# Will this change to a Trainium2 kernel pass its check?

The kernel runs 3 model parts in a row (w2v, aftf, olmo1) on the 8 cores of one Trainium2 chip. It is written with Tile and Bass and kept as a source tree under src/, which a build step joins into one file. The check builds it, runs it in the instruction-level simulator with the race detector on, and compares the outputs with a reference. The source before the change passes.

## The change

~~~diff
--- a/src/common/columns.py
+++ b/src/common/columns.py
@@ -1,19 +1,23 @@
 from src.common.base import BF16, F32, P
+from src.common.stream import fetch
 class Columns:
     def __init__(self):
-        self.views, self.tiles = {}, {}
+        self.views, self.tiles, self.staged = {}, {}, {}
     def load(self, env, space, bank, group, names, queue):
-        nc = env.nc
         rows = {n: env.ins[n].shape[0] // P for n in names}
         total = sum(rows.values())
         assert total <= P, (group, total)
         turned = self.tiles[group] = env.hold.tile([P, total], F32, f"cols_{group}")
         stage = space.tile([total, P], BF16, f"rows_{group}")
-        at = 0
+        at, transfers = 0, []
         for n in names:
-            queue.dma_start(stage[at : at + rows[n], :], env.ins[n][:].rearrange("(r c) -> r c", c=P))
+            transfers.append((stage[at : at + rows[n], :], env.ins[n][:].rearrange("(r c) -> r c", c=P)))
             self.views[n] = turned[:, at : at + rows[n]]
             at += rows[n]
+        fetch(env, env.tc.alloc_semaphore(f"cols_{group}"), stage, transfers, queue)
+        self.staged[group] = (stage, turned, total, bank)
+    def turn(self, env, group):
+        nc, (stage, turned, total, bank) = env.nc, self.staged.pop(group)
         ps = env.arena.bank(bank, [P, total], BF16, f"turn_{group}")
         nc.tensor.transpose(ps[:], stage[:], env.consts.identity[:total, :total])
         nc.vector.tensor_copy(turned[:], ps[:])
--- a/src/common/mlp.py
+++ b/src/common/mlp.py
@@ -10,20 +10,24 @@
         loads.append(up[:, :, j * BLOCK : (j + 1) * BLOCK])
         loads.append(down[:, j * TILES : (j + 1) * TILES, :])
     return loads
-class GeluMlp:
+class Pass:
     LEAD = 2
-    def __init__(self, env, blocks, h, b_up, acc, ups, hids, release):
-        self.env, self.blocks, self.h, self.b_up, self.acc = env, blocks, h, b_up, acc
+    def __init__(self, env, blocks, h, b_up, acc, ups, hids, js=range(HID // BLOCK), cols=slice(None), release=True):
+        self.env, self.blocks, self.h, self.b_up, self.acc, self.cols = env, blocks, h, b_up, acc, cols
         self.ups, self.hids, self.release, self.at, self.open = ups, hids, release, 0, {}
+        self.tiles = [j * TILES + i for j in js for i in range(TILES)]
     def left(self):
-        return HID_TILES + self.LEAD - self.at
+        return len(self.tiles) + self.LEAD - self.at
     def step(self, count=1):
         for _ in range(min(count, self.left())):
-            if self.at < HID_TILES:
-                self._up(self.at)
+            if self.at < len(self.tiles):
+                self._up(self.tiles[self.at])
             if self.at >= self.LEAD:
-                self._down(self.at - self.LEAD)
+                self._down(self.tiles[self.at - self.LEAD])
             self.at += 1
+    def run(self):
+        self.step(self.left())
+        return self
     def _up(self, t):
         nc, (j, i), ps = self.env.nc, divmod(t, TILES), self.ups()
         w = self.blocks[2 * j].view
@@ -36,7 +40,8 @@
         w = self.blocks[2 * j + 1].view
         for m in range(KT):
             start = t == 0 and self.acc.opens_bank(m)
-            nc.tensor.matmul(self.acc[m], w[:, i, m * P : (m + 1) * P], hid[:], start=start, stop=t == HID_TILES - 1, skip_group_check=True)
+            out = self.acc[m][:, self.cols]
+            nc.tensor.matmul(out, w[:, i, m * P : (m + 1) * P], hid[:], start=start, stop=t == HID_TILES - 1, skip_group_check=True)
         if self.release and i == TILES - 1:
             self.blocks[2 * j].done()
             self.blocks[2 * j + 1].done()
--- a/src/common/stream.py
+++ b/src/common/stream.py
@@ -11,9 +11,14 @@
         return one
     def done(self):
         self.stream.release(self)
+def fetch(env, sem, tile, transfers, queue=None):
+    with env.tc.tile_critical(name="fetch", done={(sem, 16 * len(transfers)): [tile]}):
+        for dst, src in transfers:
+            (queue or env.nc.sync).dma_start(dst, src).then_inc(sem, 16)
 class Stream:
     def __init__(self, env, slots):
         self.env, self.slots, self.blocks, self.loaded, self.freed = env, slots, [], 0, 0
+        self.sems = [env.tc.alloc_semaphore(f"slot{i}") for i in range(SLOTS)]
     def plan(self, loads):
         new = [Block(self, src if isinstance(src, list) else [src]) for src in loads]
         self.blocks += new
@@ -25,8 +30,8 @@
             for src in block.srcs:
                 _, k, n = src.shape
                 block.views.append(slot[:, at : at + k * n].rearrange("p (k n) -> p k n", k=k))
-                self.env.nc.sync.dma_start(block.views[-1], src)
                 at += k * n
+            fetch(self.env, self.sems[self.loaded % SLOTS], slot, list(zip(block.views, block.srcs)))
             self.loaded += 1
     def release(self, block):
         block.over = True
--- /dev/null
+++ b/src/common/warm.py
@@ -0,0 +1,8 @@
+from src.common.base import BANK, F32, P
+def warm(env, bank, us):
+    mean = env.consts.mean[:]
+    moving = mean.unsqueeze(1).broadcast_to([P, BANK // P, P])
+    ps = env.arena.bank(bank, [P, BANK], F32, "warm_ps")
+    for _ in range(round(us / 0.265)):
+        env.nc.tensor.matmul(ps[:].rearrange("p (t c) -> p t c", c=P), mean, moving, start=True, stop=True)
+
--- a/src/schedule.py
+++ b/src/schedule.py
@@ -12,10 +12,11 @@
 from src.common.env import Env
 from src.common.exchange import session
 from src.common.lands import FirstLands, LastLands
-from src.common.mlp import GeluMlp
+from src.common.mlp import Pass
 from src.common.project import Accumulators
 from src.common.rows import to_rows
 from src.common.stream import SLOT, Stream
+from src.common.warm import warm
 from src.olmo1 import config as olmo1_config
 from src.olmo1 import entry, finish, glu
 from src.olmo1 import loads as olmo1_loads
@@ -23,13 +24,13 @@
 from src.w2v import loads as w2v_loads
 from src.w2v import output, own
 from src.w2v.attend import attend
-from src.w2v.config import NEXT, OWN, REST
+from src.w2v.config import FULL, NEXT, OWN, REST
 def run(tc, ins, outs):
     with ExitStack() as st:
         env = Env(tc, tc.nc, ins, outs)
         env.arena = Arena(st, tc)
         env.hold = env.arena.space("hold")
-        st.enter_context(tc.manual_schedule(engines={ENG.PE}))
+        st.enter_context(tc.manual_schedule(engines={ENG.PE, ENG.SP}))
         env.consts, env.cols = Consts(env), Columns()
         env.stream = Stream(env, env.arena.space("ring").turns(SLOTS, [P, SLOT], BF16, "slot"))
         plan = env.stream.plan
@@ -48,34 +49,43 @@
     nc, arena = env.nc, env.arena
     w2v, aftf, _ = weights
     side = arena.space("lands", skip=12 * 1024)
-    side_rows = env.hold
+    rows, held = env.hold, {}
     def first_columns():
-        env.cols.load(env, side_rows, 5, "w2v_first", w2v_config.FIRST_VECTORS, nc.scalar)
-    attend(env, first_columns, w2v, lands.mix)
-    env.cols.load(env, side_rows, 6, "w2v", w2v_config.VECTORS, nc.gpsimd)
-    env.cols.load(env, side_rows, 7, "rest", aftf_config.VECTORS + olmo1_config.VECTORS, nc.gpsimd)
-    near = Near(env, side)
+        env.cols.load(env, rows, 5, "w2v_first", w2v_config.FIRST_VECTORS, nc.scalar)
+    def more_loads():
+        env.cols.load(env, rows, 6, "w2v", w2v_config.VECTORS, nc.sync)
+        env.cols.load(env, rows, 7, "rest", aftf_config.VECTORS + olmo1_config.VECTORS, nc.sync)
+        held["near"] = Near(env, side)
+        held["rows"] = own.load_rows(env, side)
+    attend(env, first_columns, more_loads, w2v, lands.mix)
+    env.cols.turn(env, "w2v")
+    env.cols.turn(env, "rest")
+    near = held["near"]
     near.exponentials()
+    warm(env, 4, 2.5)
     near.turn()
     tail = arena.space("work")
     z = tail.tile([P, KT, OWN], F32, "w2v_z")
     h2 = tail.tile([P, KT, OWN], BF16, "w2v_h2")
     y = env.hold.tile([P, KT, OWN], BF16, "y0")
-    hids = [tail.turns(4, [P, c.stop - c.start], BF16, f"w2v_hid{i}") for i, c in enumerate((NEXT, REST))]
+    every = slice(0, OWN)
+    hids = {c.stop: tail.turns(4, [P, c.stop - c.start], BF16, f"w2v_hid{c.start}_{c.stop}") for c in (NEXT, REST)}
     scratch = tail.over()
     zb = scratch.tile([P, KT, OWN], BF16, "w2v_zb")
-    res = own.residual(env, scratch)
+    res = own.residual(env, scratch, *held["rows"])
+    warm(env, 4, 2.5)
     own.out_project(env, w2v.w_o, lands.mix, res, z, zb)
+    wide_hids = scratch.turns(4, [P, OWN], BF16, "w2v_hid")
     own.norm(env, scratch, z, zb, h2)
-    def mlp(cols, banks, hid, release):
-        n = cols.stop - cols.start
-        ups = arena.banks((0, 1, 2), [P, n], F32, "w2v_up_ps")
-        acc = Accumulators(env, banks, n, f"w2v_acc{n}_")
-        return GeluMlp(env, w2v.mlp, h2[:, :, cols], env.cols["w2v_b_up"], acc, ups, hid, release), acc
-    first, first_acc = mlp(NEXT, (6,), hids[0], False)
-    rest, rest_acc = mlp(REST, (5, 7), hids[1], True)
-    first.step(first.left())
-    output.add_up(env, first_acc, z, y, NEXT)
+    acc = Accumulators(env, (5, 6, 7), OWN, "w2v_acc")
+    def mlp(js, cols, hid, release):
+        ups = arena.banks((0, 1, 2), [P, cols.stop - cols.start], F32, "w2v_up_ps")
+        return Pass(env, w2v.mlp, h2[:, :, cols], env.cols["w2v_b_up"], acc, ups, hid, js, cols, release)
+    mlp(range(0, FULL), every, wide_hids, True).run()
+    own.add_bias(env, z)
+    mlp(range(FULL, 8), NEXT, hids[NEXT.stop], False).run()
+    rest = mlp(range(FULL, 8), REST, hids[REST.stop], True)
+    output.add_up(env, acc, z, y, NEXT)
     rows = tail.over()
     x = y[:, :, NEXT]
     a = tail.over()
@@ -86,7 +96,7 @@
     norm.mean()
     norm.variance(load, then=tables.GELU)
     aftf_own.gather_norm(env, norm, h, lands.h1)
-    rest.step(12)
+    rest.step(10)
     b = a.over()
     f = Features(env, b, aftf, lands.h1, near.turned)
     f.keys()
@@ -97,22 +107,23 @@
     rest.step(2)
     f.mix(mix[:])
     env.links.scatter([(lands.mix1[:], mix[:])], "R p (S a) -> S p R a")
-    rest.step(rest.left())
-    output.add_up(env, rest_acc, z, y, REST)
+    rest.run()
+    output.add_up(env, acc, z, y, REST)
     c = a.over()
     o = aftf_own.Own(env, c, x, aftf.w_o, lands.mix1)
     o.project()
     o.second_norm()
     acc = Accumulators(env, (6,), 64, "aftf_acc")
+    every = slice(0, 64)
     hid = c.turns(4, [P, 64], BF16, "aftf_hid")
     ups = arena.banks((0, 1, 2), [P, 64], F32, "aftf_up_ps")
-    m = GeluMlp(env, aftf.mlp, o.h, env.cols["aftf_b_mup"], acc, ups, hid, True)
+    m = Pass(env, aftf.mlp, o.h, env.cols["aftf_b_mup"], acc, ups, hid)
     m.step(4)
     rows = c.over()
     env.links.gather(output.send_next(env, rows, y, lands.y0) + output.send_rest(env, rows, y, lands.y0), "R t d -> S (R t) d")
-    m.step(m.left())
+    m.run()
     y1 = env.hold.tile([P, KT, 64], BF16, "y1")
-    output.add_up(env, acc, o.z, y1, slice(0, 64))
+    output.add_up(env, acc, o.z, y1, every)
     env.nc.scalar.dma_start(env.outs[0][:, :], lands.y0)
     return y1, rows
 def last_layer(env, weights, lands, y1, tail):
--- a/src/w2v/attend.py
+++ b/src/w2v/attend.py
@@ -1,6 +1,6 @@
 from src.common import tables
-from src.common.base import BF16, P
-from src.w2v.config import HEAD_ROWS, TAIL, TOKENS
+from src.common.base import BF16, CORES, P
+from src.w2v.config import OWN
 from src.w2v.entry import Entry
 from src.w2v.maxima import Maxima
 from src.w2v.mixing import Mixing
@@ -20,17 +20,20 @@
     *(("E", 1, 0, 3), ("E", 1, 0, 4), ("E", 1, 1, 0), ("S", 1, 0), ("E", 1, 1, 1), ("F", 1, 0), ("S", 1, 1), ("E", 1, 1, 2), ("F", 1, 1)),
     *(("E", 1, 1, 3), ("E", 1, 1, 4), ("S", 1, 2), ("S", 1, 3), ("F", 1, 2), ("S", 1, 4), ("F", 1, 3), ("F", 1, 4)),
 ]
-def attend(env, first_columns, weights, own):
+def attend(env, first_columns, more_loads, weights, own):
     tables.switch(env, tables.LOGEXP)
     work, ring = env.arena.space("work"), env.arena.space("ring", skip=env.arena.base_of_slot(8))
     entry = Entry(env, ring)
-    entry.load()
+    first_columns()
+    entry.load(0, 2)
+    env.stream.fill(1)
+    entry.load(2, 5)
     env.stream.fill(8)
-    first_columns()
+    env.cols.turn(env, "w2v_first")
     heads = Heads(env, work)
     proj = Projection(env, ring, weights.qkv, entry.h, heads)
     proj.fold()
-    mix = work.tile([P, TOKENS], BF16, "mix")
+    mix = work.tile([P, CORES, OWN], BF16, "mix")
     maxima = Maxima(env, work, heads)
     mixing = Mixing(env, work, heads, proj.bias[:, 2:3], mix)
     def step(*names):
@@ -51,13 +54,12 @@
     for name in PROJECT:
         step(name)
     weights.qkv.done()
+    more_loads()
     env.stream.fill(16)
     for name in MIX_FIRST:
         step(name)
     mixing.more_banks()
     for name in MIX_SECOND:
         step(name)
-    pattern = "R p (S a) -> S p R a"
-    pairs = [(own[:, :, TAIL:], mix[:, 0:HEAD_ROWS]), (own[:, :, 0:TAIL], mix[:, HEAD_ROWS:TOKENS])]
-    env.links.scatter(pairs, pattern)
+    env.links.scatter([(own[:], mix[:])], "R p S a -> S p R a")
 
--- a/src/w2v/config.py
+++ b/src/w2v/config.py
@@ -15,6 +15,7 @@
 REST = slice(0, TAIL + EVEN)
 NEXT = slice(TAIL + EVEN, OWN)
 HEAD_ROWS = 1024
+FULL = 4
 FIRST_VECTORS = ["w2v_g_a", "w2v_b_a", "w2v_b_q", "w2v_b_k", "w2v_b_v"]
 VECTORS = ["w2v_b_o", "w2v_g_m", "w2v_b_m", "w2v_b_up", "w2v_b_down"]
 
--- a/src/w2v/entry.py
+++ b/src/w2v/entry.py
@@ -1,5 +1,6 @@
 from src.common.base import ALU, BF16, D, KT, P
 from src.common.norm import RowStats
+from src.common.stream import fetch
 from src.w2v.config import EPS, TILES, TOKENS
 ON_POOL = (4, 6, 8)
 class Entry:
@@ -10,10 +11,10 @@
         self.h = space.tile([P, KT, TOKENS], BF16, "h_all")
         self.stats, self.columns = RowStats(env, space, 2, 3), {}
         self.turned = env.arena.banks((0, 1), [P, KT, P], BF16, "turned")
-    def load(self):
+    def load(self, first, last):
         x = self.env.ins["w2v_x"][:, :].rearrange("(i t p) d -> i p t d", p=P, t=2)
-        for i, tile in enumerate(self.x):
-            self.env.nc.sync.dma_start(tile[:], x[i])
+        for i, tile in list(enumerate(self.x))[first:last]:
+            fetch(self.env, self.env.tc.alloc_semaphore(f"x_rows{i}"), tile, [(tile[:], x[i])])
     def turn(self, t):
         nc, x = self.env.nc, self.x[t // 2][:, t % 2, :]
         if t % 2 == 0:
--- a/src/w2v/mixing.py
+++ b/src/w2v/mixing.py
@@ -1,5 +1,5 @@
-from src.common.base import ACT, ALU, BANK, BF16, F32, P
-from src.w2v.config import CHUNKS, E, HEAD_ROWS, HEADS, SCALE, SEG, SEG_TILES, SEGS
+from src.common.base import ACT, ALU, BANK, BF16, CORES, F32, P
+from src.w2v.config import CHUNKS, E, HEADS, SCALE, SEG, SEG_TILES, SEGS, TAIL
 class Mixing:
     def __init__(self, env, space, heads, bias, mix):
         self.env, self.heads, self.bias, self.mix = env, heads, bias, mix
@@ -35,10 +35,13 @@
     def turn(self, s, i):
         nc, rows, tp = self.env.nc, self.open.pop((s, i)), self.turn_ps()
         nc.tensor.transpose(tp[:], rows[:].rearrange("p h e -> p (h e)"), self.env.consts.identity[:])
-        col = s * SEG + i * P
-        dst, src = self.mix[:, col : col + P], tp[:]
-        if col < HEAD_ROWS:
-            dst = dst.rearrange("p (two t) -> p two t", two=2)
-            src = src.rearrange("p (t two) -> p two t", two=2)
+        t = s * SEG_TILES + i
+        if t < CORES:
+            dst = self.mix[:, t, TAIL:].rearrange("p (two t) -> p two t", two=2)
+            src = tp[:].rearrange("p (t two) -> p two t", two=2)
+        else:
+            first = (t - CORES) * (P // TAIL)
+            dst = self.mix[:, first : first + P // TAIL, 0:TAIL]
+            src = tp[:].rearrange("p (o t) -> p o t", t=TAIL)
         nc.scalar.activation(dst, src, ACT.Identity, bias=self.bias)
 
--- a/src/w2v/output.py
+++ b/src/w2v/output.py
@@ -2,7 +2,7 @@
 from src.common.rows import to_rows
 from src.w2v.config import HEAD_ROWS, NEXT, REST, TAIL
 def add_up(env, acc, z, y, cols):
-    acc.drain(lambda ps, m: env.nc.vector.tensor_tensor(y[:, m, cols], ps, z[:, m, cols], ALU.add))
+    acc.drain(lambda ps, m: env.nc.vector.tensor_tensor(y[:, m, cols], ps[:, :, cols], z[:, m, cols], ALU.add))
 def _heads(land, parity):
     return land[0:HEAD_ROWS, :].rearrange("(r two) d -> two r d", two=2)[parity]
 def send_next(env, space, y, land):
--- a/src/w2v/own.py
+++ b/src/w2v/own.py
@@ -5,15 +5,16 @@
 from src.common.project import Accumulators, project
 from src.common.rows import from_rows
 from src.w2v.config import EPS, EVEN, HEAD_ROWS, ODD, OWN, TAIL
-def residual(env, space):
-    nc, b = env.nc, env.cols["w2v_b_o"]
+def load_rows(env, space):
+    pid, x, n = env.nc.sync.partition_id(), env.ins["w2v_x"], EVEN + ODD
+    rows = space.tile([n, D], BF16, "own_rows")
+    env.nc.sync.dma_start(rows[:], x[bass.ds(pid * n, n), :])
+    tail = space.tile([TAIL, D], BF16, "own_tail_rows")
+    env.nc.sync.dma_start(tail[:], x[bass.ds(pid * TAIL + HEAD_ROWS, TAIL), :])
+    return rows, tail
+def residual(env, space, rows, tail):
+    nc, b, n = env.nc, env.cols["w2v_b_o"], EVEN + ODD
     out = space.tile([P, KT, OWN], F32, "w2v_res")
-    pid, x = nc.sync.partition_id(), env.ins["w2v_x"]
-    n = EVEN + ODD
-    rows = space.tile([n, D], BF16, "own_rows")
-    nc.sync.dma_start(rows[:], x[bass.ds(pid * n, n), :])
-    tail = space.tile([TAIL, D], BF16, "own_tail_rows")
-    nc.sync.dma_start(tail[:], x[bass.ds(pid * TAIL + HEAD_ROWS, TAIL), :])
     ps = from_rows(env, 6, tail, TAIL, "own_tail")
     nc.vector.tensor_tensor(out[:, :, 0:TAIL], ps[:], b.unsqueeze(2).broadcast_to([P, KT, TAIL]), ALU.add)
     ps = from_rows(env, 7, rows, n, "own")
@@ -30,11 +31,12 @@
     acc.drain(add)
     for block in w_o:
         block.done()
+def add_bias(env, z):
+    bias = env.cols["w2v_b_down"]
+    env.nc.gpsimd.tensor_tensor(z[:], z[:], bias.unsqueeze(2).broadcast_to([P, KT, OWN]), ALU.add)
 def norm(env, space, z, zb, out):
     fn = FeatureNorm(env, space, 3, z[:], zb, EPS, "w2v_fn", env.cols["w2v_g_m"], env.cols["w2v_b_m"])
     fn.mean()
     fn.variance(then=tables.GELU)
     fn.finish(out)
-    bias = env.cols["w2v_b_down"]
-    env.nc.gpsimd.tensor_tensor(z[:], z[:], bias.unsqueeze(2).broadcast_to([P, KT, OWN]), ALU.add)
 
~~~

## Review

The diff puts ENG.SP beside ENG.PE in manual_schedule, replaces GeluMlp by Pass, and lets three passes, over every column, NEXT and REST, share one accumulator acc in src/schedule.py. In which order do the rest.step calls and the arena spaces stand in the source before the change?

~~~text
$ cat -n src/schedule.py | sed -n '26,104p'
26	from src.w2v.config import NEXT, OWN, REST
27	def run(tc, ins, outs):
28	    with ExitStack() as st:
29	        env = Env(tc, tc.nc, ins, outs)
30	        env.arena = Arena(st, tc)
31	        env.hold = env.arena.space("hold")
32	        st.enter_context(tc.manual_schedule(engines={ENG.PE}))
33	        env.consts, env.cols = Consts(env), Columns()
34	        env.stream = Stream(env, env.arena.space("ring").turns(SLOTS, [P, SLOT], BF16, "slot"))
35	        plan = env.stream.plan
36	        weights = (
37	            w2v_loads.Weights(plan(w2v_loads.loads(ins))),
38	            aftf_loads.Weights(plan(aftf_loads.loads(ins))),
39	            olmo1_loads.Weights(plan(olmo1_loads.loads(ins))),
40	        )
41	        lands = FirstLands(env)
42	        with session(env, lands, 4):
43	            y1, tail = first_layers(env, weights, lands)
44	        lands = LastLands(env)
45	        with session(env, lands, 6):
46	            last_layer(env, weights[2], lands, y1, tail)
47	def first_layers(env, weights, lands):
48	    nc, arena = env.nc, env.arena
49	    w2v, aftf, _ = weights
50	    side = arena.space("lands", skip=12 * 1024)
51	    side_rows = env.hold
52	    def first_columns():
53	        env.cols.load(env, side_rows, 5, "w2v_first", w2v_config.FIRST_VECTORS, nc.scalar)
54	    attend(env, first_columns, w2v, lands.mix)
55	    env.cols.load(env, side_rows, 6, "w2v", w2v_config.VECTORS, nc.gpsimd)
56	    env.cols.load(env, side_rows, 7, "rest", aftf_config.VECTORS + olmo1_config.VECTORS, nc.gpsimd)
57	    near = Near(env, side)
58	    near.exponentials()
59	    near.turn()
60	    tail = arena.space("work")
61	    z = tail.tile([P, KT, OWN], F32, "w2v_z")
62	    h2 = tail.tile([P, KT, OWN], BF16, "w2v_h2")
63	    y = env.hold.tile([P, KT, OWN], BF16, "y0")
64	    hids = [tail.turns(4, [P, c.stop - c.start], BF16, f"w2v_hid{i}") for i, c in enumerate((NEXT, REST))]
65	    scratch = tail.over()
66	    zb = scratch.tile([P, KT, OWN], BF16, "w2v_zb")
67	    res = own.residual(env, scratch)
68	    own.out_project(env, w2v.w_o, lands.mix, res, z, zb)
69	    own.norm(env, scratch, z, zb, h2)
70	    def mlp(cols, banks, hid, release):
71	        n = cols.stop - cols.start
72	        ups = arena.banks((0, 1, 2), [P, n], F32, "w2v_up_ps")
73	        acc = Accumulators(env, banks, n, f"w2v_acc{n}_")
74	        return GeluMlp(env, w2v.mlp, h2[:, :, cols], env.cols["w2v_b_up"], acc, ups, hid, release), acc
75	    first, first_acc = mlp(NEXT, (6,), hids[0], False)
76	    rest, rest_acc = mlp(REST, (5, 7), hids[1], True)
77	    first.step(first.left())
78	    output.add_up(env, first_acc, z, y, NEXT)
79	    rows = tail.over()
80	    x = y[:, :, NEXT]
81	    a = tail.over()
82	    norm = aftf_own.first_norm(env, a, x)
83	    h = a.tile([P, KT, 64], BF16, "aftf_h")
84	    mix = a.tile([P, aftf_config.TOKENS], BF16, "aftf_mix")
85	    load = tables.switch(env, tables.LOGEXP)
86	    norm.mean()
87	    norm.variance(load, then=tables.GELU)
88	    aftf_own.gather_norm(env, norm, h, lands.h1)
89	    rest.step(12)
90	    b = a.over()
91	    f = Features(env, b, aftf, lands.h1, near.turned)
92	    f.keys()
93	    f.values()
94	    f.gates()
95	    rest.step(2)
96	    f.turns()
97	    rest.step(2)
98	    f.mix(mix[:])
99	    env.links.scatter([(lands.mix1[:], mix[:])], "R p (S a) -> S p R a")
100	    rest.step(rest.left())
101	    output.add_up(env, rest_acc, z, y, REST)
102	    c = a.over()
103	    o = aftf_own.Own(env, c, x, aftf.w_o, lands.mix1)
104	    o.project()
~~~

Lines 89-101 of src/schedule.py show Features working between rest.step calls, while the diff moves the open accumulator from banks 5 and 7 to 5, 6 and 7. Which bank numbers do Features, gather_norm, Near, from_rows and others take, and where are OWN, TAIL and SLOTS set?

~~~text
$ grep -rnE '\.bank\(|\.banks\(|Accumulators\(|from_rows\(|FeatureNorm\(|RowStats\(|warm\(|to_rows\(|^(OWN|TAIL|EVEN|ODD|SLOTS|SLOT|BANK|TILES|SEG|KT|P|CORES) |def (bank|banks|space|over|turns|tile)\b' src
src/olmo1/config.py:8:OWN = 64
src/olmo1/finish.py:14:    ps = env.arena.bank(4 + t, [P, OUT], F32, "share_ps")
src/olmo1/glu.py:7:    banks = [arena.banks((2 * side, 2 * side + 1), [P, TOKENS], F32, f"glu_ps{side}") for side in range(2)]
src/olmo1/glu.py:25:        ps = env.arena.bank(4 * (1 - t % 2) + c, [P, BANK], F32, "down_ps")
src/olmo1/entry.py:7:    norm = FeatureNorm(env, space, 3, y1[:], y1, EPS, "olmo_fn")
src/schedule.py:72:        ups = arena.banks((0, 1, 2), [P, n], F32, "w2v_up_ps")
src/schedule.py:73:        acc = Accumulators(env, banks, n, f"w2v_acc{n}_")
src/schedule.py:106:    acc = Accumulators(env, (6,), 64, "aftf_acc")
src/schedule.py:108:    ups = arena.banks((0, 1, 2), [P, 64], F32, "aftf_up_ps")
src/schedule.py:121:    rows = to_rows(env, tail, 4, y1[:], 64, "y1")
src/common/norm.py:30:        self.stat = lambda what: env.arena.bank(bank, [P, self.n], F32, f"{name}_{what}")
src/common/base.py:3:P = 128
src/common/base.py:4:CORES = 8
src/common/base.py:6:KT = D // P
src/common/base.py:15:BANK = 512
src/common/arena.py:5:SLOTS = 16
src/common/arena.py:22:    def space(self, zone, skip=0, size=None):
src/common/arena.py:26:    def bank(self, number, shape, dtype, name):
src/common/arena.py:29:    def banks(self, numbers, shape, dtype, name):
src/common/arena.py:30:        return Turns(lambda i: self.bank(numbers[i % len(numbers)], shape, dtype, name))
src/common/arena.py:45:    def tile(self, shape, dtype, name):
src/common/arena.py:47:    def turns(self, n, shape, dtype, name):
src/common/arena.py:50:    def over(self):
src/common/stream.py:3:SLOT = 4096
src/common/mlp.py:5:TILES = BLOCK // P
src/common/project.py:6:        self.held = [env.arena.bank(b, [P, self.per, n], F32, f"{name}{i}") for i, b in enumerate(numbers)]
src/common/rows.py:2:def to_rows(env, space, bank, y, tokens, name):
src/common/rows.py:4:    ps = env.arena.bank(bank, [tokens, KT, P], BF16, f"{name}_ps")
src/common/rows.py:10:def from_rows(env, bank, x, tokens, name):
src/common/rows.py:11:    ps = env.arena.bank(bank, [P, KT, tokens], BF16, f"{name}_ps")
src/common/columns.py:17:        ps = env.arena.bank(bank, [P, total], BF16, f"turn_{group}")
src/aftf/config.py:3:TILES = TOKENS // P
src/aftf/config.py:4:OWN = 64
src/aftf/near.py:20:            ps = self.env.arena.bank(4 + r % 2, [P, TILES, P], BF16, "near_turn")
src/aftf/own.py:7:    return FeatureNorm(env, space, 3, x, x, EPS, "aftf_fn", env.cols["aftf_g_a"], env.cols["aftf_b_a"])
src/aftf/own.py:20:        self.norm = FeatureNorm(env, space, 4, self.z[:], self.zb, EPS, "aftf_fn2", cols["aftf_g_m"], cols["aftf_b_m"])
src/aftf/own.py:23:        acc = Accumulators(self.env, (3,), OWN, "aftf_o_ps")
src/aftf/features.py:12:        ps = self.env.arena.bank(bank, [P, TOKENS], F32, f"aftf_proj{j}")
src/aftf/features.py:33:        ps = self.env.arena.bank(bank, [P, TILES, P], BF16, f"{name}_turn")
src/aftf/features.py:37:    def turns(self):
(63 lines in all)
~~~

The grep listed src/aftf/features.py 12 and 33 as taking a bank from a variable, to_rows at src/common/rows.py 4 likewise, and Accumulators in src/common/project.py 6; the OWN of w2v and TAIL are not among the printed lines. Which bank numbers do Features.keys, values, gates and turns pass between the rest.step calls, given acc now lives in 5, 6 and 7?

~~~text
$ cat -n src/aftf/features.py | sed -n '1,75p'
1	from src.common.base import ACT, ALU, AX, BF16, F32, KT, P
2	from src.aftf.config import TILES, TOKENS
3	class Features:
4	    def __init__(self, env, space, weights, h, near_t):
5	        self.env, self.weights, self.h, self.near_t = env, weights, h, near_t
6	        flat = [P, TOKENS]
7	        self.heavy, self.held = space.tile(flat, BF16, "heavy"), space.tile(flat, BF16, "heavy_v")
8	        self.gate, self.gated, self.inv = (space.tile(flat, F32, n) for n in ("gate", "gated", "den_inv"))
9	        self.rows = {n: space.tile([P, TILES, P], BF16, f"{n}_rows") for n in ("num", "den")}
10	        self.columns = {n: space.tile([P, 1], F32, n) for n in ("k_top", "k_shift", "half_bq")}
11	    def _project(self, j, bank):
12	        ps = self.env.arena.bank(bank, [P, TOKENS], F32, f"aftf_proj{j}")
13	        for k in range(KT):
14	            self.env.nc.tensor.matmul(ps[:], self.weights.kvq.views[j][:, k, :], self.h[:, :, k, :], start=k == 0, stop=k == KT - 1)
15	        return ps
16	    def keys(self):
17	        nc, b, ps = self.env.nc, self.env.cols["aftf_b_k"][:, 0:1], self._project(0, 3)
18	        top, shift = self.columns["k_top"], self.columns["k_shift"]
19	        nc.vector.tensor_reduce(top[:], ps[:], axis=AX.X, op=ALU.max)
20	        nc.vector.tensor_tensor(top[:], top[:], b, ALU.add)
21	        nc.vector.tensor_tensor(shift[:], b, top[:], ALU.subtract)
22	        nc.scalar.activation(self.heavy[:], ps[:], ACT.Exp, bias=shift[:])
23	    def values(self):
24	        ps = self._project(1, 4)
25	        self.env.nc.vector.scalar_tensor_tensor(self.held[:], ps[:], self.env.cols["aftf_b_v"][:, 0:1], self.heavy[:], ALU.add, ALU.mult)
26	    def gates(self):
27	        nc, ps, half = self.env.nc, self._project(2, 6), self.columns["half_bq"]
28	        nc.gpsimd.tensor_scalar(half[:], self.env.cols["aftf_b_q"][:, 0:1], 0.5, None, ALU.mult)
29	        nc.scalar.activation(self.gate[:], ps[:], ACT.Tanh, bias=half[:], scale=0.5)
30	        nc.gpsimd.tensor_scalar(self.gate[:], self.gate[:], 1.0, 0.5, ALU.add, ALU.mult)
31	        self.weights.kvq.done()
32	    def _turn(self, x, name, bank):
33	        ps = self.env.arena.bank(bank, [P, TILES, P], BF16, f"{name}_turn")
34	        for t in range(TILES):
35	            self.env.nc.tensor.transpose(ps[:, t, :], x[:, t * P : (t + 1) * P], self.env.consts.identity[:])
36	        return ps
37	    def turns(self):
38	        den, num = self._turn(self.heavy, "den", 3), self._turn(self.held, "num", 4)
39	        self.env.nc.scalar.copy(self.rows["den"][:], den[:])
40	        self.env.nc.vector.tensor_copy(self.rows["num"][:], num[:])
41	    def _sum(self, name, bank):
42	        acc = self.env.arena.bank(bank, [P, TOKENS], F32, f"{name}_ps")
43	        for r in range(TILES):
44	            c = slice(r * P, TOKENS)
45	            self.env.nc.tensor.matmul(acc[:, c], self.rows[name][:, r, :], self.near_t[:, r, c], start=r == 0, stop=r == TILES - 1, skip_group_check=True)
46	        return acc
47	    def mix(self, out):
48	        nc = self.env.nc
49	        den = self._sum("den", 3)
50	        nc.vector.reciprocal(self.inv[:], den[:])
51	        num = self._sum("num", 4)
52	        nc.vector.tensor_tensor(self.gated[:], num[:], self.gate[:], ALU.mult)
53	        nc.vector.tensor_tensor(out, self.gated[:], self.inv[:], ALU.mult)
~~~

Lines 17, 24, 27 and 38 of src/aftf/features.py answer the bank question: gates takes bank 6 (line 27), keys 3, values 4, turns 3 and 4, so gates falls in acc's span of 5, 6, 7. Hazards: bank 6 shared, SP queue order, slot semaphores, warm on bank 4, side-space overlap. Does Arena.bank end the earlier tile?

~~~text
$ cat -n src/common/arena.py | sed -n '1,70p'
1	from math import prod
2	from concourse import mybir
3	from src.common.base import KIB
4	SLOT_BYTES = 8 * KIB
5	SLOTS = 16
6	ZONES = dict(hold=11 * KIB, lands=24 * KIB + 512, work=44 * KIB, ring=SLOTS * SLOT_BYTES)
7	LIMIT = 207 * KIB + 768
8	ALIGN = 32
9	BANK_BYTES = 2 * KIB
10	class Arena:
11	    def __init__(self, stack, tc):
12	        assert sum(ZONES.values()) <= LIMIT, sum(ZONES.values())
13	        self.sbuf = stack.enter_context(tc.sbuf_pool(name="arena", bufs=1))
14	        self.psum = stack.enter_context(tc.psum_pool(name="banks", bufs=1))
15	        self.base, at = {}, 0
16	        for name, size in ZONES.items():
17	            self.base[name] = at
18	            at += size
19	    @staticmethod
20	    def base_of_slot(n):
21	        return n * SLOT_BYTES
22	    def space(self, zone, skip=0, size=None):
23	        end = self.base[zone] + (ZONES[zone] if size is None else skip + size)
24	        assert end <= self.base[zone] + ZONES[zone]
25	        return Space(self, zone, self.base[zone] + skip, end)
26	    def bank(self, number, shape, dtype, name):
27	        assert number * BANK_BYTES + prod(shape[1:]) * mybir.dt.size(dtype) <= 8 * BANK_BYTES
28	        return self.psum.tile(shape, dtype, name=name, offset=number * BANK_BYTES)
29	    def banks(self, numbers, shape, dtype, name):
30	        return Turns(lambda i: self.bank(numbers[i % len(numbers)], shape, dtype, name))
31	class Turns:
32	    def __init__(self, make):
33	        self.make, self.count = make, 0
34	    def __call__(self):
35	        self.count += 1
36	        return self.make(self.count - 1)
37	class Space:
38	    def __init__(self, arena, zone, at, end):
39	        self.arena, self.zone, self.at, self.end = arena, zone, at, end
40	    def _take(self, shape, dtype):
41	        at, size = self.at, prod(shape[1:]) * mybir.dt.size(dtype)
42	        self.at += -(-size // ALIGN) * ALIGN
43	        assert self.at <= self.end, f"{self.zone}: {self.at - self.end} bytes too many"
44	        return at
45	    def tile(self, shape, dtype, name):
46	        return self.arena.sbuf.tile(shape, dtype, name=name, offset=self._take(shape, dtype))
47	    def turns(self, n, shape, dtype, name):
48	        places = [self._take(shape, dtype) for _ in range(n)]
49	        return Turns(lambda i: self.arena.sbuf.tile(shape, dtype, name=name, offset=places[i % n]))
50	    def over(self):
51	        return Space(self.arena, self.zone, self.at, self.end)
~~~

Arena.bank (lines 26-28) requests a psum tile at a fixed offset of number times BANK_BYTES and ends no tile itself, so release is the library's. How does Accumulators spread the KT parts over banks 5, 6, 7, and does drain or opens_bank let part m of bank 6 go before the REST pass?

~~~text
$ cat -n src/common/project.py | sed -n '1,35p'
1	from src.common.base import BANK, F32, KT, P
2	class Accumulators:
3	    def __init__(self, env, numbers, n, name):
4	        self.n, self.per = n, BANK // n
5	        assert len(numbers) * self.per >= KT
6	        self.held = [env.arena.bank(b, [P, self.per, n], F32, f"{name}{i}") for i, b in enumerate(numbers)]
7	    def __getitem__(self, m):
8	        return self.held[m // self.per][:, m % self.per, :]
9	    def opens_bank(self, m):
10	        return m % self.per == 0
11	    def drain(self, fn):
12	        for i, bank in enumerate(self.held):
13	            m = slice(i * self.per, min((i + 1) * self.per, KT))
14	            if m.start < KT:
15	                fn(bank[:, : m.stop - m.start, :], m)
16	def project(env, acc, weights, act):
17	    for m in range(KT):
18	        for k in range(KT):
19	            env.nc.tensor.matmul(acc[m], weights(k)[:, m * P : (m + 1) * P], act(k), start=k == 0, stop=k == KT - 1)
~~~

In src/common/project.py part m lies in held bank m // per, and neither drain nor opens_bank releases a bank. Arena.bank passes offset to the psum pool: where does the library handle a tile whose offset overlaps a live tile, by a wait, a refusal or a release?

~~~text
$ grep -rnE 'offset.*overlap|overlap.*offset|def tile\(|overlap|release.*tile|deadlock|Deadlock' lib/concourse
(library or docs, not printed)
~~~

Accumulators has room for per = BANK // n parts in each bank, and drain hands the parts of each bank below KT to a function, releasing none; the lib grep pointed to tile_scheduler.py 95-149 on deadlocks. Which values have D, KT, OWN, TAIL and TOKENS, fixing which parts m lie in bank 6?

~~~text
$ grep -rnE '^[A-Z0-9_]+(, [A-Z0-9_]+)* = ' src
src/olmo1/config.py:2:TOKENS = 256
src/olmo1/config.py:3:ROW_TILES = TOKENS // P
src/olmo1/config.py:4:WIDTH = 2048
src/olmo1/config.py:5:KT2 = WIDTH // P
src/olmo1/config.py:6:HID = 1024
src/olmo1/config.py:7:HID_TILES = HID // P
src/olmo1/config.py:8:OWN = 64
src/olmo1/config.py:9:SENDERS = TOKENS // OWN
src/olmo1/config.py:10:EPS = 1e-6
src/olmo1/config.py:11:OUT = 256
src/olmo1/config.py:12:VECTORS = ["olmo1_g_m"]
src/olmo1/loads.py:4:PAIR = 2 * P
src/common/base.py:3:P = 128
src/common/base.py:4:CORES = 8
src/common/base.py:5:D = 1024
src/common/base.py:6:KT = D // P
src/common/base.py:7:BF16 = mybir.dt.bfloat16
src/common/base.py:8:F32 = mybir.dt.float32
src/common/base.py:9:ACT = mybir.ActivationFunctionType
src/common/base.py:10:ALU = mybir.AluOpType
src/common/base.py:11:AX = mybir.AxisListType
src/common/base.py:12:ENG = mybir.EngineType
src/common/base.py:13:PSUM = bass.MemoryType.PSUM
src/common/base.py:14:ALL = [list(range(CORES))]
src/common/base.py:15:BANK = 512
src/common/base.py:16:KIB = 1024
src/common/arena.py:4:SLOT_BYTES = 8 * KIB
src/common/arena.py:5:SLOTS = 16
src/common/arena.py:6:ZONES = dict(hold=11 * KIB, lands=24 * KIB + 512, work=44 * KIB, ring=SLOTS * SLOT_BYTES)
src/common/arena.py:7:LIMIT = 207 * KIB + 768
src/common/arena.py:8:ALIGN = 32
src/common/arena.py:9:BANK_BYTES = 2 * KIB
src/common/stream.py:3:SLOT = 4096
src/common/tables.py:2:LOGEXP = "natural_log_exp_and_others"
src/common/tables.py:3:GELU = "gelu_apprx_tanh_and_others"
src/common/tables.py:4:SILU = "silu_and_others"
src/common/tables.py:5:ORDER = mybir.DependencyInfo(mybir.DependencyClass.NoSync, mybir.DependencyReason.DATA)
src/common/mlp.py:3:HID = 4096
src/common/mlp.py:4:BLOCK = 512
src/common/mlp.py:5:TILES = BLOCK // P
(78 lines in all)
~~~

D = 1024 and P = 128 give KT = 8; the list was cut before the OWN, TAIL and TOKENS of w2v, so those stay unseen. With bank 6 asked for by gates while acc is unfinished, what do the Tile pages say about reusing a slot whose old tile has later accesses: release, wait, error?

~~~text
$ grep -rnE '[Rr]eleas|stale|overlap|slot|[Dd]eadlock|offset=' docs
(library or docs, not printed)
~~~

The list points at docs/SKILL.md 167 and 169, which name a Tile page section on waits and on offset tiles; the slot rule itself was not shown. On that Tile page, which lines tell what an offset tile over a still-used tile does to the scheduler?

~~~text
$ grep -rnE 'offset=|overlap|same bytes|[Dd]eadlock detected|last use|after it is released|later access|released' docs/programming-models/02-tile.md
grep: docs/programming-models/02-tile.md: No such file or directory
~~~

That path does not exist, so the slot rule is still open; the other listed pages lie below docs/trainium-docs, so the Tile page likely lies there as well. Which of its lines tell what happens when an offset tile covers bytes of a tile that is still used later?

~~~text
$ grep -rnE 'offset=|overlap|same bytes|[Dd]eadlock detected|last use|later access|released|old tile' docs/trainium-docs/programming-models/02-tile.md
(library or docs, not printed)
~~~

Tile page lines 48, 50 and 206 showed: the first write of a tile placed with offset= waits for the last use of the tiles whose writes to its bytes came before, and under manual_schedule the build stops when the written order of a listed engine leaves one of its instructions waiting for a slot freed by nothing but an instruction written later on that engine. Which OWN and TAIL set per = BANK // OWN, so that acc does write bank 6?

~~~text
$ cat -n src/w2v/config.py | sed -n '1,25p'
1	from src.common.base import P
2	TOKENS = 1280
3	TILES = TOKENS // P
4	SEG = 640
5	SEGS = TOKENS // SEG
6	SEG_TILES = SEG // P
7	E = 64
8	HEADS = 2
9	SCALE = 0.125
10	EPS = 1e-5
11	CHUNKS = ((0, 2), (2, 5))
12	HALF = SEG // 2
13	TAIL, EVEN, ODD = 32, 64, 64
14	OWN = TAIL + EVEN + ODD
15	REST = slice(0, TAIL + EVEN)
16	NEXT = slice(TAIL + EVEN, OWN)
17	HEAD_ROWS = 1024
18	FIRST_VECTORS = ["w2v_g_a", "w2v_b_a", "w2v_b_q", "w2v_b_k", "w2v_b_v"]
19	VECTORS = ["w2v_b_o", "w2v_g_m", "w2v_b_m", "w2v_b_up", "w2v_b_down"]
~~~

OWN is 160, so per is 512 // 160 = 3 and bank 6 holds m 3 to 5; that shows gates writes bytes that acc still uses. The diff also places own_rows and own_tail_rows in Near's side space, where an out-of-space assert could fire first. What does Near take there?

~~~text
$ cat -n src/aftf/near.py | sed -n '1,30p'
1	from src.common.base import ACT, ALU, AX, BF16, F32, P
2	from src.aftf.config import TILES, TOKENS
3	class Near:
4	    def __init__(self, env, space):
5	        self.env = env
6	        self.pos = space.tile([P, TILES, TOKENS], BF16, "pos")
7	        self.rows = space.tile([P, TILES, TOKENS], BF16, "near_rows")
8	        self.top = space.tile([P, TILES], F32, "pos_top")
9	        self.turned = env.hold.tile([P, TILES, TOKENS], BF16, "near_t")
10	        env.nc.sync.dma_start(self.pos[:], env.ins["aftf_pos"][:, :].rearrange("(t p) r -> p t r", p=P))
11	    def exponentials(self):
12	        nc, near = self.env.nc, self.rows
13	        nc.vector.tensor_reduce(self.top[:], self.pos[:], axis=AX.X, op=ALU.max, negate=True)
14	        for t in range(TILES):
15	            nc.scalar.activation(near[:, t, :], self.pos[:, t, :], ACT.Exp, bias=self.top[:, t : t + 1])
16	        pattern = [[P, TILES], [-1, TOKENS]]
17	        nc.gpsimd.affine_select(near[:], near[:], pattern=pattern, compare_op=ALU.is_ge, fill=0.0, base=0, channel_multiplier=1)
18	    def turn(self):
19	        for r in range(TILES):
20	            ps = self.env.arena.bank(4 + r % 2, [P, TILES, P], BF16, "near_turn")
21	            for t in range(r, TILES):
22	                self.env.nc.tensor.transpose(ps[:, t, :], self.rows[:, t, r * P : (r + 1) * P], self.env.consts.identity[:])
23	            self.env.nc.vector.tensor_copy(self.turned[:, r, r * P :], ps[:, r:, :].rearrange("p t c -> p (t c)"))
~~~

Near takes pos, near_rows and a small top in the side space; their size depends on aftf TOKENS, which was not printed, so the fit of own_rows there stays open. Does the check on the changed kernel stop in a cycle of waits?

## Verdict

1. The change joins the two w2v accumulators: before, NEXT used bank 6, drained by add_up (src/schedule.py 78) ahead of Features, and REST used banks 5 and 7. Now one acc of width OWN = 160 holds banks 5, 6, 7 until the add_up for REST.
2. src/common/project.py 4-8: per = 512 // 160 = 3, so bank 6 holds m = 3, 4, 5.
3. REST covers j = 4 to 7, 4 tiles each (HID 4096, BLOCK 512): 16 tiles plus LEAD 2 make 18 steps. rest.step(10) leaves 8, whose matmuls still write bank 6.
4. Between them f.gates projects into bank 6 (src/aftf/features.py 27, 12-14), at the same psum offset (src/common/arena.py 28).
5. The Tile page, lines 48 and 206: the first write of a tile placed with offset= waits for the last use of the tiles whose writes to its bytes came before, and under manual_schedule the build stops when the written order of a listed engine leaves one of its instructions waiting for a slot freed by nothing but an instruction written later on that engine. PE is in manual_schedule, so the gates matmul stands ahead of the remaining REST matmuls and waits for them and for add_up. That is a cycle and weighs most.
6. Open: the SP order and slot semaphores of fetch, the warm calls on bank 4, and the fit of own_rows in the lands space were not closed; an earlier failure there is less likely than the bank 6 cycle.

Forecast: deadlock.

## The check

~~~text
tile_stack_w2v_aftf_olmo1.py: 36 modules, 1096 lines
E   concourse.bass_interp.DeadlockException: Deadlock detected!
E   Tile slot_2330 (needed by I-3946, InstRemoteWaitInc from src/common/stream.py:15) is waiting for a slot of tag 'offset=204288 bytes=8192 bufs=1 align_bytes=32' of pool 'arena' (bufs=1); all of that tag's slots are held by slot_711.
E   Tile aftf_proj2_2230 (needed by I-2231, InstMatmult from src/aftf/features.py:14) is waiting for a slot of tag 'offset=12288 bytes=2048 bufs=1 align_bytes=32' of pool 'banks' (bufs=1); all of that tag's slots are held by w2v_acc1_1301.
E   Tile aftf_res_2427 (needed by I-2431, InstTensorTensor from src/aftf/own.py:18) is waiting for a slot of tag 'offset=52736 bytes=2048 bufs=1 align_bytes=32' of pool 'arena' (bufs=1); live tiles on the bytes of that tag's free slots: heavy_2197, heavy_v_2198.
E   If the tiles on a line above must be live at the same time, raise bufs= for their tag or give some of them another tag.
E   If tiles on the same bytes must be live at the same time, give one of them other bytes, for example with offset= or a larger ring window.
Core 0 deadlocked waiting for tile slot slot_2330 (space=SB, bytes=1048576, tag=Some("offset=204288 bytes=8192 bufs=1 align_bytes=32_arena_95")) in I-3946
Core 0 deadlocked waiting for tile slot aftf_proj2_2230 (space=PSUM, bytes=262144, tag=Some("offset=12288 bytes=2048 bufs=1 align_bytes=32_banks_98")) in I-2231
Core 0 deadlocked waiting for tile slot aftf_res_2427 (space=SB, bytes=262144, tag=Some("offset=52736 bytes=2048 bufs=1 align_bytes=32_arena_95")) in I-2431
(cores stuck: [0]; every core's waits and its program are in check.log)
1 failed
~~~

## Finding the cause

The output names aftf_proj2 waiting for bank 6 bytes held by w2v_acc1, plus slot_2330 and aftf_res_2427, which may merely follow. The list of bank users was cut. Do gather_norm or anything else in src/aftf, between the add_up for NEXT and that for REST, take bank 5, 6 or 7?

~~~text
$ grep -rnE 'bank\(|banks\(|Accumulators\(|_rows\(|FeatureNorm\(|RowStats\(|_project\(|_turn\(|_sum\(' src/aftf
src/aftf/near.py:20:            ps = self.env.arena.bank(4 + r % 2, [P, TILES, P], BF16, "near_turn")
src/aftf/own.py:7:    return FeatureNorm(env, space, 3, x, x, EPS, "aftf_fn", env.cols["aftf_g_a"], env.cols["aftf_b_a"])
src/aftf/own.py:20:        self.norm = FeatureNorm(env, space, 4, self.z[:], self.zb, EPS, "aftf_fn2", cols["aftf_g_m"], cols["aftf_b_m"])
src/aftf/own.py:23:        acc = Accumulators(self.env, (3,), OWN, "aftf_o_ps")
src/aftf/features.py:11:    def _project(self, j, bank):
src/aftf/features.py:12:        ps = self.env.arena.bank(bank, [P, TOKENS], F32, f"aftf_proj{j}")
src/aftf/features.py:17:        nc, b, ps = self.env.nc, self.env.cols["aftf_b_k"][:, 0:1], self._project(0, 3)
src/aftf/features.py:24:        ps = self._project(1, 4)
src/aftf/features.py:27:        nc, ps, half = self.env.nc, self._project(2, 6), self.columns["half_bq"]
src/aftf/features.py:32:    def _turn(self, x, name, bank):
src/aftf/features.py:33:        ps = self.env.arena.bank(bank, [P, TILES, P], BF16, f"{name}_turn")
src/aftf/features.py:38:        den, num = self._turn(self.heavy, "den", 3), self._turn(self.held, "num", 4)
src/aftf/features.py:41:    def _sum(self, name, bank):
src/aftf/features.py:42:        acc = self.env.arena.bank(bank, [P, TOKENS], F32, f"{name}_ps")
src/aftf/features.py:49:        den = self._sum("den", 3)
src/aftf/features.py:51:        num = self._sum("num", 4)
~~~

Of the listed bank users in src/aftf, gates alone takes one of banks 5, 6 and 7 between the two add_up calls. The output also names slot_2330, needed by a line of src/common/stream.py, as waiting for slot_711. Does Stream.fill free slots in written order, so that this wait ends once the REST pass can go on?

~~~text
$ cat -n src/common/stream.py | sed -n '1,50p'
1	from src.common.arena import SLOTS
2	from src.common.base import BF16, P
3	SLOT = 4096
4	class Block:
5	    def __init__(self, stream, srcs):
6	        self.stream, self.srcs, self.views, self.over = stream, srcs, None, False
7	        assert all(s.shape[0] == P for s in srcs) and sum(s.shape[1] * s.shape[2] for s in srcs) <= SLOT
8	    @property
9	    def view(self):
10	        (one,) = self.views
11	        return one
12	    def done(self):
13	        self.stream.release(self)
14	def fetch(env, sem, tile, transfers, queue=None):
15	    with env.tc.tile_critical(name="fetch", done={(sem, 16 * len(transfers)): [tile]}):
16	        for dst, src in transfers:
17	            (queue or env.nc.sync).dma_start(dst, src).then_inc(sem, 16)
18	class Stream:
19	    def __init__(self, env, slots):
20	        self.env, self.slots, self.blocks, self.loaded, self.freed = env, slots, [], 0, 0
21	        self.sems = [env.tc.alloc_semaphore(f"slot{i}") for i in range(SLOTS)]
22	    def plan(self, loads):
23	        new = [Block(self, src if isinstance(src, list) else [src]) for src in loads]
24	        self.blocks += new
25	        return new
26	    def fill(self, upto):
27	        while self.loaded < min(upto, len(self.blocks)):
28	            block = self.blocks[self.loaded]
29	            slot, at, block.views = self.slots(), 0, []
30	            for src in block.srcs:
31	                _, k, n = src.shape
32	                block.views.append(slot[:, at : at + k * n].rearrange("p (k n) -> p k n", k=k))
33	                at += k * n
34	            fetch(self.env, self.sems[self.loaded % SLOTS], slot, list(zip(block.views, block.srcs)))
35	            self.loaded += 1
36	    def release(self, block):
37	        block.over = True
38	        while self.freed < len(self.blocks) and self.blocks[self.freed].over:
39	            self.freed += 1
40	        self.fill(self.freed + SLOTS)
41	def row_tiles(w):
42	    return w[:, :].rearrange("(k p) n -> p k n", p=P)
~~~

In src/aftf gates is the caller that asks for bank 6; the rest take 3 and 4, with near_turn alternating 4 and 5 earlier. Stream.release frees blocks in written order (src/common/stream.py 36-40). Does the list of loads place a block of the REST half in slot_711, so that its wait follows from gates?

~~~text
$ grep -rnE 'class Weights|def loads|blocks|views|loads|append|plan\(|fill\(|done\(\)' src/w2v
src/w2v/own.py:33:        block.done()
src/w2v/loads.py:1:from src.common.mlp import mlp_loads
src/w2v/loads.py:3:def loads(ins):
src/w2v/loads.py:6:    return [qkv, w_o[:, 0:4, :], w_o[:, 4:8, :], *mlp_loads(ins["w2v_w_up"], ins["w2v_w_down"])]
src/w2v/loads.py:7:class Weights:
src/w2v/loads.py:8:    def __init__(self, blocks):
src/w2v/loads.py:9:        self.qkv, self.w_o, self.mlp = blocks[0], blocks[1:3], blocks[3:]
src/w2v/attend.py:23:def attend(env, first_columns, more_loads, weights, own):
src/w2v/attend.py:29:    env.stream.fill(1)
src/w2v/attend.py:31:    env.stream.fill(8)
src/w2v/attend.py:56:    weights.qkv.done()
src/w2v/attend.py:57:    more_loads()
src/w2v/attend.py:58:    env.stream.fill(16)
src/w2v/qkv.py:33:        for j, w in enumerate(self.block.views):
src/w2v/qkv.py:36:        for j, w in enumerate(self.block.views):
~~~

src/w2v/loads.py 6-9 puts mlp from block 3, so block 15 is mlp block 12, the up part of j = 6, which the REST pass still needs after step(10); its refill likely just follows from gates. Is moving the gates projection off bank 6 enough for the build and the run?

The message names aftf_proj2, needed by src/aftf/features.py 14, at psum offset 12288, which is 6 times 2048, held by w2v_acc1. The change replaced the two accumulators (bank 6 for NEXT, banks 5 and 7 for REST) by one in (5, 6, 7) of width 160, so per is 3 and w2v_acc1 in bank 6 carries m 3 to 5 through the REST pass. gates at src/aftf/features.py 27 still asks for bank 6 after rest.step(10), with 8 of 18 steps left. PE keeps the written order, so gates waits for REST matmuls behind it. slot_711 and heavy are likely held as a consequence: their users stand behind gates. The Accumulators line in src/schedule.py set it off. Bank 3 is free again once keys has read its projection.

~~~diff
--- a/src/aftf/features.py
+++ b/src/aftf/features.py
@@ -24,7 +24,7 @@
         ps = self._project(1, 4)
         self.env.nc.vector.scalar_tensor_tensor(self.held[:], ps[:], self.env.cols["aftf_b_v"][:, 0:1], self.heavy[:], ALU.add, ALU.mult)
     def gates(self):
-        nc, ps, half = self.env.nc, self._project(2, 6), self.columns["half_bq"]
+        nc, ps, half = self.env.nc, self._project(2, 3), self.columns["half_bq"]
         nc.gpsimd.tensor_scalar(half[:], self.env.cols["aftf_b_q"][:, 0:1], 0.5, None, ALU.mult)
         nc.scalar.activation(self.gate[:], ps[:], ACT.Tanh, bias=half[:], scale=0.5)
         nc.gpsimd.tensor_scalar(self.gate[:], self.gate[:], 1.0, 0.5, ALU.add, ALU.mult)
~~~

The build likely finds no cycle: gates waits in bank 3 for the reduce and Exp of keys, which need no later PE work, and den_turn waits for the Tanh. The check likely passes; the open point is the semaphores of fetch and the SP order, which were not closed.

~~~text
tile_stack_w2v_aftf_olmo1.py: 36 modules, 1096 lines
Relative error of output 0 in the simulator: 3.456e-03
Relative error of output 1 in the simulator: 4.556e-03
Relative error of output 2 in the simulator: 5.575e-03
1 passed
~~~

## Why

The change replaces the accumulator for NEXT in bank 6 and the one for REST in banks 5 and 7 with a single one in banks 5, 6 and 7. With OWN at 160, per is 3, so w2v_acc1 in bank 6 carries m 3 to 5 through the REST pass. In src/aftf/features.py, gates still asked for bank 6 after rest.step(10), with 8 of the 18 REST steps written behind it and PE under manual_schedule. Its matmul thus waited for PE matmuls written after it. The build stopped and named aftf_proj2 as waiting for w2v_acc1. Moving gates to bank 3, with no other edit, passed. In these runs, gates failed in a bank whose earlier tile still had matmuls written after gates, and held in a bank whose earlier tiles had all theirs written before gates.

Read before the verdict: src/schedule.py:26-104, src/aftf/features.py:1-75, src/common/arena.py:1-70, src/common/project.py:1-35, src/w2v/config.py:1-25, src/aftf/near.py:1-30.
